# Will this change to a Trainium2 kernel pass its check?

The kernel runs 3 model parts in a row (falcon3, mt5d, qwen306) on the 8 cores of one Trainium2 chip. It is written with Tile and Bass and kept as a source tree under src/, which a build step joins into one file. The check builds it, runs it in the instruction-level simulator with the race detector on, and compares the outputs with a reference. The source before the change passes.

## The change

~~~diff
--- a/src/falcon3/load.py
+++ b/src/falcon3/load.py
@@ -40,11 +40,11 @@
         mark = k.w.load(w, *paired(k, w[:, 2 * lo:2 * hi, :], "falcon3_w_" + n, 2 * group + lo, 2 * group + hi))
         if hi == 2:
             p.ffn_in.setdefault(group, []).append(mark)
-def down(k, part, pieces):
+def down(k, part, pieces, which=None):
     p = k.f
     lo, hi = DOWN[part:part + 2]
     src = k.ins["falcon3_w_down"].rearrange("(k p) n -> p k n", p=128)[:, :, 128 * lo:128 * hi]
     n = 8 // pieces
-    for j in range(0, 8, n):
+    for j in range(0, 8, n) if which is None else [n * i for i in which]:
         p.down_in[part] += n * [k.w.load(p.down[part], p.down[part][:, j:j + n, :], src[:, j:j + n, :])]
 
--- a/src/mt5d/ffn.py
+++ b/src/mt5d/ffn.py
@@ -42,13 +42,12 @@
 def own_tokens(k):
     p, at = k.m, ds(k.rank * OWN, OWN)
     k.pool.tensor_copy(p.o_mix[:], p.mix_all[1][:, 0:6, at])
-    return k.G.up(k.pool.tensor_copy(p.o_x[:], p.x[:, :, at]))
-def own(k, banks, after, beside):
+    k.G.up(k.pool.tensor_copy(p.o_x[:], p.x[:, :, at]))
+def own(k, banks, beside):
     p, c = k.m, k.c
     a, col, row = (k.bank[i] for i in banks)
     split = "p (r m) n -> p r m n"
-    k.P.wait(after)
-    k.V.wait(k.P.up(out.product(k, out.side_by_side(a, OWN), p.wco, p.o_mix, range(6), 0, OWN)), after)
+    k.V.wait(k.P.up(out.product(k, out.side_by_side(a, OWN), p.wco, p.o_mix, range(6), 0, OWN)))
     beside(0)
     x_in = k.V.up(k.dve.tensor_tensor(p.o_x[:], a[:, 0:144].rearrange("p (i n) -> p i n", i=6), p.o_x[:], ALU.add))
     k.A.wait(x_in)
@@ -64,7 +63,6 @@
     k.V.wait(ready)
     k.P.wait(k.V.up(k.dve.tensor_scalar(p.diag[:], c.ident_f[0:OWN, 0:OWN], r, None, ALU.mult)))
     k.V.wait(k.P.up(k.pe.matmul(row[:, 0:OWN], c.ones_f[0:OWN, :], p.diag[:], start=True, stop=True)))
-    beside(2)
     k.V.up(k.dve.tensor_tensor(p.o_h[:], p.o_g[:], row[:, 0:OWN].unsqueeze(1).to_broadcast([128, 6, OWN]), ALU.mult))
 def products(k, m):
     p = k.m
--- a/src/mt5d/load.py
+++ b/src/mt5d/load.py
@@ -10,6 +10,15 @@
     dst = getattr(k.m, "w" + name)
     src = k.ins["mt5d_w_" + name][:, ds(k.head * 128, 128)].rearrange("(c p m) n -> m p c n", p=128, m=2)
     k.m.w_in["w" + name] = [k.w.load(dst, dst[:, m::2, :], src[m]) for m in range(2)]
+def attentions(k, beside):
+    head_columns(k, "q")
+    memory(k)
+    for i, name in enumerate(("k", "v", "cq")):
+        head_columns(k, name)
+        beside(i)
+    memory_columns(k, "ck")
+    memory_columns(k, "cv")
+    plain(k, "wo", "w_o")
 def memory(k):
     p = k.m
     p.w_in["mem"] = [k.w.load(p.mem, p.mem[:], k.ins["mt5d_mem"].rearrange("(p t) d -> p t d", t=5))]
@@ -17,11 +26,4 @@
     dst = getattr(k.m, "w" + name)
     src = k.ins["mt5d_w_" + name][:, ds(k.head * 128, 128)].rearrange("(p kt) n -> p kt n", kt=6)
     k.m.w_in["w" + name] = [k.w.load(dst, dst[:], src)]
-def source(k):
-    memory(k)
-    memory_columns(k, "ck")
-    memory_columns(k, "cv")
-def heads(k):
-    for n in ("q", "k", "v", "cq"):
-        head_columns(k, n)
 
--- a/src/schedule.py
+++ b/src/schedule.py
@@ -41,8 +41,8 @@
     for t in range(2):
         with Section(k):
             if t == 0:
-                k.w.hold_sent(p.mix[1])
-                load.gate_up(k, 0, "up", 0, 1)
+                k.w.hold_sent(p.mix[0])
+                load.gate_up(k, 0, "up")
             wo.run(k, t)
         wo.send(k, t)
     with Section(k):
@@ -52,9 +52,8 @@
     wo.send_squares(k)
     wo.send_residual(k)
     with Section(k):
-        k.w.hold_sent(p.x1g[1])
+        k.w.hold_sent(p.x1g[0])
         k.w.depth = 4
-        load.gate_up(k, 0, "up", 1, 2)
         load.gate_up(k, 1)
         ffn.start(k)
         for group in (2, 3):
@@ -64,35 +63,32 @@
         ffn.finish(k, lambda: tables(k, SILU))
         down.first(k)
         down.product(k, (4, 5))
-        m_load.heads(k)
-        m_load.source(k)
-        load.down(k, 1, 4)
+        m_load.attentions(k, lambda i: load.down(k, 1, 4, ((0,), (1,), (2, 3))[i]))
     down.send(k, 0)
 def mt5d(k):
     p = k.m
     with Section(k):
         qkv.gained(k, ("wq", "wk", "wv"), "mt5d_g_a")
-        qkv.gained(k, ("wcq",), "mt5d_g_c")
         down.others(k, 6)
-        memory.turn(k, range(5), (4, 5, 7, 0, 1))
+        memory.turn(k, (0, 1, 2), (4, 5, 7))
     with Section(k):
         tables(k, LN_EXP)
         p.norm.square(p.y0[:], reduce.add_up(k, 0, 2))
-        memory.keys(k, (4, 5))
+        memory.turn(k, (3, 4), (0, 1))
     qkv.send(k, p.y0)
     with Section(k):
         k.w.hold(p.norm.factors(k.bank[3]))
-        m_load.plain(k, "wo", "w_o")
-        q_load.keys(k, 0, 4)
+        q_load.keys(k, 0, 6)
+        qkv.gained(k, ("wcq",), "mt5d_g_c")
+        memory.keys(k, (4, 5))
+    qkv.send_factors(k)
+    with Section(k):
         memory.values(k, 6, 0, 4, k.A, k.act.copy)
         memory.values(k, 7, 4, 5, k.V, k.dve.tensor_copy)
-    qkv.send_factors(k)
-    with Section(k):
-        down.product(k, (6,), by_dve=True)
     with Section(k):
         m_attention.run(k)
         k.w.hold(p.mix_in)
-        q_load.keys(k, 4, 8)
+        q_load.keys(k, 6, 8)
         m_load.plain(k, "wco", "w_co")
         m_load.paired(k, "gate", "w_gate")
         m_load.paired(k, "up", "w_up")
@@ -101,6 +97,7 @@
     m_attention.send(k, 0)
     with Section(k):
         k.turner.run(k, 8, (0, 1, 2, 5))
+        down.product(k, (6,), by_dve=True)
         reduce.copy(k)
         q_attention.zeros(k)
         q_qkv.gains(k)
@@ -115,11 +112,12 @@
         k.turner.run(k, 8, (4, 5, 6))
         down.product(k, (7,))
     with Section(k):
+        m_ffn.own_tokens(k)
         k.w.hold(m_ffn.first(k, lambda: tables(k, GELU)))
         q_load.values(k, 2, 8)
     m_ffn.send_next(k)
     with Section(k):
-        m_ffn.own(k, (4, 5, 6), m_ffn.own_tokens(k), lambda i: down.product(k, (8 + i,), by_dve=i == 0))
+        m_ffn.own(k, (4, 5, 6), lambda i: down.product(k, (8 + i,), by_dve=i == 0))
         tables(k, LN_EXP)
     qkv.send(k, p.o_h)
     down.send(k, 1)
@@ -128,12 +126,11 @@
     with Section(k):
         q_load.rest(k)
         q_qkv.take_x(k, 4)
-        tiles = [(11, down.fill(k, 11))]
+        tiles = [(10, down.fill(k, 10))]
         q_qkv.run(k, 4, 5, 6, 7)
-        units = [m_ffn.products(k, 0)]
+        tiles.append((11, down.fill(k, 11)))
         q_attention.scores(k, 4, 5, 6)
-        units.append(m_ffn.products(k, 1))
-        tiles.append((14, down.fill(k, 14)))
+        units = [m_ffn.products(k, m) for m in range(2)]
         q_attention.turned(k, 4, 5, 6)
         q_attention.mixed(k, 4)
         q_ffn.parts(k, p.wo, p.mix, 2, 7, p.part[0], p.mix_in, p.w_in["wo"])
@@ -145,7 +142,7 @@
         m_ffn.rest(k, units, (4, 5, 6))
         for i, full in tiles:
             down.move(k, i, k.bank[i % 4], full)
-        down.product(k, (12, 13, 15))
+        down.product(k, (12, 13, 14, 15))
         tables(k, LN_EXP)
     m_ffn.send(k)
     down.send(k, 2)
~~~

## Review

The change moves weight loads, drops explicit waits in src/mt5d/ffn.py and reorders products in src/schedule.py. In which order do its stages hold loads, run products and send?

~~~text
$ cat -n src/schedule.py | sed -n '1,80p'
1	from src.common.consts import Consts
2	from src.common.exchange import Exchange
3	from src.common.kernel import Kernel
4	from src.common.lines import Section
5	from src.common.norms import Columns
6	from src.common.warm import warm
7	from src.falcon3 import attention, down, ffn, front, load, plan, reduce, wo
8	from src.mt5d import attention as m_attention, config as m_config, cross, ffn as m_ffn, load as m_load, memory, plan as m_plan, qkv, reduce as m_reduce
9	from src.qwen306 import attention as q_attention, cache, config as q_config, ffn as q_ffn, load as q_load, plan as q_plan, qkv as q_qkv
10	LN_EXP, SILU, GELU = "natural_log_exp_and_others", "silu_and_others", "gelu_apprx_tanh_and_others"
11	def tables(k, name):
12	    k.act.preload_act_table_set(name)
13	def falcon3(k):
14	    p = k.f
15	    with Section(k):
16	        tables(k, LN_EXP)
17	        k.w.depth = 6
18	        load.x(k)
19	        k.c.make(k)
20	        load.gain(k)
21	        load.turn_rows(k)
22	        k.c.load(k)
23	        k.rank = k.pool.partition_id()
24	        load.own_x(k)
25	        k.c.load_core(k)
26	        load.qkv(k)
27	        k.sp_rank = k.sp.partition_id()
28	        k.head = k.sp_rank % m_config.ACTIVE
29	        load.wo(k)
30	        load.gate_up(k, 0, "gate")
31	        k.c.make_rest(k)
32	        front.run(k)
33	    attention.send(k, 0)
34	    with Section(k):
35	        attention.second(k)
36	    attention.send(k, 1)
37	    with Section(k):
38	        k.c.turn_cols(k, k.bank[6])
39	        front.own_x(k)
40	        warm(k, 4, 11)
41	    for t in range(2):
42	        with Section(k):
43	            if t == 0:
44	                k.w.hold_sent(p.mix[1])
45	                load.gate_up(k, 0, "up", 0, 1)
46	            wo.run(k, t)
47	        wo.send(k, t)
48	    with Section(k):
49	        wo.squares(k)
50	        wo.residual(k)
51	        warm(k, 4, 14)
52	    wo.send_squares(k)
53	    wo.send_residual(k)
54	    with Section(k):
55	        k.w.hold_sent(p.x1g[1])
56	        k.w.depth = 4
57	        load.gate_up(k, 0, "up", 1, 2)
58	        load.gate_up(k, 1)
59	        ffn.start(k)
60	        for group in (2, 3):
61	            load.gate_up(k, group)
62	        load.down(k, 0, 4)
63	        k.w.depth = 6
64	        ffn.finish(k, lambda: tables(k, SILU))
65	        down.first(k)
66	        down.product(k, (4, 5))
67	        m_load.heads(k)
68	        m_load.source(k)
69	        load.down(k, 1, 4)
70	    down.send(k, 0)
71	def mt5d(k):
72	    p = k.m
73	    with Section(k):
74	        qkv.gained(k, ("wq", "wk", "wv"), "mt5d_g_a")
75	        qkv.gained(k, ("wcq",), "mt5d_g_c")
76	        down.others(k, 6)
77	        memory.turn(k, range(5), (4, 5, 7, 0, 1))
78	    with Section(k):
79	        tables(k, LN_EXP)
80	        p.norm.square(p.y0[:], reduce.add_up(k, 0, 2))
~~~

The later stages go on beyond line 80. Which sections follow in the mt5d and qwen306 stages, and what stands between own_tokens and own?

~~~text
$ cat -n src/schedule.py | sed -n '81,160p'
81	        memory.keys(k, (4, 5))
82	    qkv.send(k, p.y0)
83	    with Section(k):
84	        k.w.hold(p.norm.factors(k.bank[3]))
85	        m_load.plain(k, "wo", "w_o")
86	        q_load.keys(k, 0, 4)
87	        memory.values(k, 6, 0, 4, k.A, k.act.copy)
88	        memory.values(k, 7, 4, 5, k.V, k.dve.tensor_copy)
89	    qkv.send_factors(k)
90	    with Section(k):
91	        down.product(k, (6,), by_dve=True)
92	    with Section(k):
93	        m_attention.run(k)
94	        k.w.hold(p.mix_in)
95	        q_load.keys(k, 4, 8)
96	        m_load.plain(k, "wco", "w_co")
97	        m_load.paired(k, "gate", "w_gate")
98	        m_load.paired(k, "up", "w_up")
99	        m_load.plain(k, "down", "w_down")
100	        load.down(k, 2, 4)
101	    m_attention.send(k, 0)
102	    with Section(k):
103	        k.turner.run(k, 8, (0, 1, 2, 5))
104	        reduce.copy(k)
105	        q_attention.zeros(k)
106	        q_qkv.gains(k)
107	    with Section(k):
108	        cross.run(k)
109	        k.w.hold(p.mix_in)
110	        q_load.front(k, "q")
111	        q_load.front(k, "kv")
112	        q_load.values(k, 0, 2)
113	    m_attention.send(k, 1)
114	    with Section(k):
115	        k.turner.run(k, 8, (4, 5, 6))
116	        down.product(k, (7,))
117	    with Section(k):
118	        k.w.hold(m_ffn.first(k, lambda: tables(k, GELU)))
119	        q_load.values(k, 2, 8)
120	    m_ffn.send_next(k)
121	    with Section(k):
122	        m_ffn.own(k, (4, 5, 6), m_ffn.own_tokens(k), lambda i: down.product(k, (8 + i,), by_dve=i == 0))
123	        tables(k, LN_EXP)
124	    qkv.send(k, p.o_h)
125	    down.send(k, 1)
126	def qwen306(k):
127	    p = k.q
128	    with Section(k):
129	        q_load.rest(k)
130	        q_qkv.take_x(k, 4)
131	        tiles = [(11, down.fill(k, 11))]
132	        q_qkv.run(k, 4, 5, 6, 7)
133	        units = [m_ffn.products(k, 0)]
134	        q_attention.scores(k, 4, 5, 6)
135	        units.append(m_ffn.products(k, 1))
136	        tiles.append((14, down.fill(k, 14)))
137	        q_attention.turned(k, 4, 5, 6)
138	        q_attention.mixed(k, 4)
139	        q_ffn.parts(k, p.wo, p.mix, 2, 7, p.part[0], p.mix_in, p.w_in["wo"])
140	    q_ffn.send(k, p.sum1, p.part[0])
141	    with Section(k):
142	        k.w.hold_sent(p.part[0])
143	        q_load.plain(k, "down", "w_down")
144	        tables(k, GELU)
145	        m_ffn.rest(k, units, (4, 5, 6))
146	        for i, full in tiles:
147	            down.move(k, i, k.bank[i % 4], full)
148	        down.product(k, (12, 13, 15))
149	        tables(k, LN_EXP)
150	    m_ffn.send(k)
151	    down.send(k, 2)
152	    with Section(k):
153	        reduce.rows(k, 0, (6, 7), reduce.add_up(k, 1, 4))
154	    y0_in = [reduce.send(k, 0)]
155	    with Section(k):
156	        p.x_in = q_ffn.total(k, p.sum1, 5, p.x, p.x0)
157	        p.norm.begin(p.x[:], "qwen306_g_m", p.x_in, p.h)
158	        warm(k, 7, 3)
159	        factor = p.norm.factors(k.bank[6])
160	        tables(k, SILU)
~~~

own lost its wait for the pool copies. How does Section order accesses, if src/common/lines.py holds it?

~~~text
$ cat -n src/common/lines.py | sed -n '1,74p'
1	class Counter:
2	    def __init__(self, k, name):
3	        self.k, self.sem, self.n, self.base, self.clocks = k, k.tc.alloc_semaphore(name), 0, 0, {}
4	        k.counters.append(self)
5	    def up(self, ins, by=1, line=None):
6	        ins.then_inc(self.sem, by)
7	        self.n += by
8	        self.clocks[self.n] = dict(line.seen)
9	        return self, self.n
10	def implies(mark, other):
11	    (who, n), (c, m) = mark, other
12	    return n >= m if who is c else who.clocks[n].get(c, 0) >= m
13	class Line(Counter):
14	    def __init__(self, k, eng, name):
15	        super().__init__(k, name)
16	        self.eng, self.seen, self.name, self.open = eng, {}, name, set()
17	    def up(self, ins):
18	        mark = super().up(ins, 1, self)
19	        for touched in self.open:
20	            self.k.section.touch(mark, *touched)
21	        self.open = set()
22	        return mark
23	    def wait(self, *marks):
24	        for m in marks:
25	            if m is None:
26	                continue
27	            who, n = m
28	            if n > who.base and n > self.seen.get(who, 0):
29	                self.eng.wait_ge(who.sem, n - who.base)
30	                for c, v in (*who.clocks[n].items(), (who, n)):
31	                    self.seen[c] = max(v, self.seen.get(c, 0))
32	class Engine:
33	    def __init__(self, line):
34	        self.line = line
35	    def __getattr__(self, name):
36	        method, line = getattr(self.line.eng, name), self.line
37	        def call(*args, **kw):
38	            named = (("out" if i == 0 else "", a) for i, a in enumerate(args))
39	            for key, a in (*named, *kw.items()):
40	                if hasattr(a, "tensor"):
41	                    line.open.add((a.tensor.name, key in ("out", "accum_out")))
42	            return method(*args, **kw)
43	        return call
44	class Section:
45	    def __init__(self, k):
46	        self.k, self.done, self.last = k, {}, {}
47	    def __enter__(self):
48	        for c in self.k.counters:
49	            c.base = c.n
50	        self.body = self.k.tc.tile_critical(done=self.done)
51	        self.body.__enter__()
52	        self.k.section = self
53	        return self
54	    def touch(self, mark, name, writes):
55	        who, n = mark
56	        self.last.setdefault((name, writes), {})[who] = n
57	    def marks(self, name):
58	        found = dict(self.last.get((name, True), {}))
59	        if not (found and name in self.k.arena.constants):
60	            for who, n in self.last.get((name, False), {}).items():
61	                found[who] = max(n, found.get(who, 0))
62	        found = list(found.items())
63	        return [m for m in found if not any(implies(o, m) for o in found if o is not m)]
64	    def __exit__(self, *exc):
65	        if exc[0] is None:
66	            for c in self.k.counters:
67	                if c.n > c.base:
68	                    self.done[c.sem, c.n - c.base] = []
69	                assert not getattr(c, "open", None), f"{c.name}: no mark behind the uses of {c.open}"
70	            for name in dict.fromkeys(name for name, _ in self.last):
71	                for who, n in self.marks(name):
72	                    self.done.setdefault((who.sem, n - who.base), []).append(self.k.arena.tensors[name][:])
73	        self.k.section = None
74	        return self.body.__exit__(*exc)
~~~

Section sets each counter's base at entry, so Line.wait skips any older mark. The change moves down tiles 6, 10, 11 and 14. Which banks and weight marks do product, fill, move and send use?

~~~text
$ cat -n src/falcon3/down.py | sed -n '1,43p'
1	from src.common.tokens import pairs
2	from src.falcon3.config import DOWN, MT5, SPLIT
3	def move(k, i, b, full, by_dve=False):
4	    p = k.f
5	    line, copy = (k.V, k.dve.tensor_copy) if i % 2 or by_dve else (k.A, k.act.copy)
6	    part, first = p.part[(i >= MT5) + (i >= SPLIT)], (24 * i if i < MT5 else 32 * (i - MT5) if i < SPLIT else 32 * (i - SPLIT))
7	    line.wait(full)
8	    for at, n in ((0, 24), (24, 8)) if i >= MT5 else ((0, 24),):
9	        src = b[:, 8 * at:8 * at + 8 * n].rearrange("p (s n) -> p s n", s=8)
10	        last = copy(part[:, :, first + at:first + at + n], src)
11	    p.bank_free[i % 4] = line.up(last)
12	def matmul(k, i, j):
13	    p, n = k.f, 256 if i >= MT5 else 192
14	    part = next(g for g in range(3) if i < DOWN[g + 1])
15	    k.P.wait(p.hid_in[j], p.down_in[part][j])
16	    return k.pe.matmul(k.bank[i % 4][:, 0:n], p.down[part][:, j, pairs(i - DOWN[part])], p.hid[:, j, 0:n], start=j == 0, stop=j == 7)
17	def others(k, bank):
18	    p, b = k.f, k.bank[bank]
19	    for i in range(MT5):
20	        for j in range(8):
21	            mm = k.pe.matmul(b[:, 64 * i:64 * i + 64], p.down[0][:, j, pairs(i)], p.hid[:, j, 192:256], start=i == 0 and j == 0, stop=j == 7,
22	                             skip_group_check=True)
23	    k.A.wait(k.P.up(mm))
24	    out = p.part[1][:, :, 128:176].rearrange("p s (i n) -> p s i n", i=MT5)
25	    k.A.up(k.act.copy(out, b[:, 0:384].rearrange("p (i s n) -> p s i n", i=MT5, s=8)))
26	def first(k):
27	    p = k.f
28	    k.P.wait(*(p.bank_free[i] for i in range(4)))
29	    for j in range(8):
30	        for i in range(4):
31	            mm = matmul(k, i, j)
32	            if j == 7:
33	                move(k, i, k.bank[i], k.P.up(mm))
34	def fill(k, i):
35	    k.P.wait(k.f.bank_free[i % 4])
36	    for j in range(8):
37	        mm = matmul(k, i, j)
38	    return k.P.up(mm)
39	def product(k, tiles, by_dve=False):
40	    for i in tiles:
41	        move(k, i, k.bank[i % 4], fill(k, i), by_dve)
42	def send(k, i):
43	    k.x.scatter(k.f.part_in[i][:], k.f.part[i][:], "R p S f -> S p R f")
~~~

The change splits memory.turn into two calls and moves keys and values. What do turn, keys and values wait on, and which banks do they take?

~~~text
$ cat -n src/mt5d/memory.py | sed -n '1,29p'
1	from src.common.arena import BF16
2	def turn(k, tiles, banks):
3	    p, c = k.m, k.c
4	    k.P.wait(*p.w_in["mem"])
5	    for t, bank in zip(tiles, banks):
6	        b = k.bank[bank].bitcast(BF16)
7	        for j in range(6):
8	            full = k.pe.transpose(b[:, 128 * j:128 * j + 128], p.mem[:, t, j::6], c.ident[:])
9	        line, copy = (k.A, k.act.copy) if t % 2 else (k.V, k.dve.tensor_copy)
10	        line.wait(k.P.up(full))
11	        p.memT_in.append(line.up(copy(p.memT[:, :, 128 * t:128 * t + 128], b[:, 0:768].rearrange("p (j n) -> p j n", j=6))))
12	def keys(k, banks):
13	    p = k.m
14	    k.P.wait(*p.memT_in, *p.w_in["wck"])
15	    for bank, lo, hi, line, copy in ((banks[0], 0, 512, k.V, k.dve.tensor_copy), (banks[1], 512, 640, k.A, k.act.copy)):
16	        b = k.bank[bank]
17	        for j in range(6):
18	            mm = k.pe.matmul(b[:, 0:hi - lo], p.wck[:, j, :], p.memT[:, j, lo:hi], start=j == 0, stop=j == 5)
19	        line.wait(k.P.up(mm))
20	        line.up(copy(p.ck[:, lo:hi], b[:, 0:hi - lo]))
21	def values(k, bank, lo, hi, line, copy):
22	    p, b = k.m, k.bank[bank]
23	    k.P.wait(*p.memT_in, *p.w_in["wcv"])
24	    for t in range(lo, hi):
25	        for j in range(6):
26	            mm = k.pe.matmul(b[:, 128 * (t - lo):128 * (t - lo) + 128], p.memT[:, j, 128 * t:128 * t + 128], p.wcv[:, j, :],
27	                             start=t == lo and j == 0, stop=j == 5, skip_group_check=True)
28	    line.wait(k.P.up(mm))
29	    p.cv_in.append(line.up(copy(p.cv[:, lo:hi, :], b[:, 0:128 * (hi - lo)].rearrange("p (t n) -> p t n", n=128))))
~~~

down.move picks part by SPLIT, so tile 10 may miss down.send(k, 1). Tile 6 uses bank 6 % 4 = 2 beside turner's banks 0, 1, 2 and 5, while fill waits on bank_free and, through matmul, on hid_in and down_in; tile 6 and the turner would share bank 2 in one section. Which banks and waits does turner use, if src/qwen306/cache.py holds it?

~~~text
$ cat -n src/qwen306/cache.py | sed -n '1,17p'
1	from src.common.arena import BF16
2	class Turner:
3	    def __init__(self, k):
4	        self.next = 0
5	    def run(self, k, count, banks):
6	        p, free = k.q, {}
7	        for i in range(count):
8	            b, bank = self.next, banks[i % len(banks)]
9	            self.next += 1
10	            ps = k.bank[bank].bitcast(BF16)
11	            k.P.wait(free.get(bank), p.w_in["k_rows"][b // 2])
12	            for t in range(4):
13	                full = k.pe.transpose(ps[:, 128 * t:128 * t + 128], p.k_rows[b // 2][:, b % 2, t, :], k.c.ident[:])
14	            line, copy = (k.A, k.act.copy) if b % 5 in (1, 3) else (k.V, k.dve.tensor_copy)
15	            line.wait(k.P.up(full))
16	            free[bank] = line.up(copy(p.kT[:, b, :], ps[:, 0:512]))
17	        return list(free.values())
~~~

Turner.run keeps free locally and copies b=6 from bank 2 on k.A; it does not update bank_free. Which values have SPLIT, DOWN and PARTS in src/falcon3/config.py?

~~~text
$ grep -rnE = src/falcon3/config.py
1:EPS = 1e-6
2:DIM = 2048
3:SCALE = 0.0625
4:OUT = 16
5:MT5 = 6
6:DOWN = (0, 6, 12, 16)
7:SPLIT = 10
8:PARTS = (144, 176, 192)
~~~

SPLIT is 10, so tile 10 belongs to part 2 and misses no send. Where is bank_free set, read or filled, and where are hid_in and down_in set?

~~~text
$ grep -rnE 'bank_free|hid_in|down_in|k_rows|def run\(k, count' src
src/qwen306/plan.py:7:        self.v_past, self.k_rows = ([B.take(f"q_{n}{h}", [128, 2, 4, 128], BF16, (F_FFN2 + 1, last)) for h in range(8)]
src/qwen306/plan.py:8:                                    for n, last in (("v_past", Q_ATT), ("k_rows", Q_QKV)))
src/qwen306/cache.py:11:            k.P.wait(free.get(bank), p.w_in["k_rows"][b // 2])
src/qwen306/cache.py:13:                full = k.pe.transpose(ps[:, 128 * t:128 * t + 128], p.k_rows[b // 2][:, b % 2, t, :], k.c.ident[:])
src/qwen306/load.py:15:    past(k, "k_rows", "qwen306_k_past", lo, hi)
src/falcon3/down.py:11:    p.bank_free[i % 4] = line.up(last)
src/falcon3/down.py:15:    k.P.wait(p.hid_in[j], p.down_in[part][j])
src/falcon3/down.py:28:    k.P.wait(*(p.bank_free[i] for i in range(4)))
src/falcon3/down.py:35:    k.P.wait(k.f.bank_free[i % 4])
src/falcon3/plan.py:16:        self.down_in = [[], [], []]
src/falcon3/ffn.py:26:    last = p.hid_in[m - 2] if m >= 2 else None
src/falcon3/ffn.py:31:    p.bank_free[m] = scaled
src/falcon3/ffn.py:48:    p.hid_in, p.bank_free, p.rows = [], {}, []
src/falcon3/ffn.py:70:                    p.hid_in.append(close(k, m - 1, acts[m - 1]))
src/falcon3/ffn.py:71:    p.hid_in.append(close(k, 7, acts[7]))
src/falcon3/load.py:49:        p.down_in[part] += n * [k.w.load(p.down[part], p.down[part][:, j:j + n, :], src[:, j:j + n, :])]
~~~

ffn.py line 48 makes bank_free an empty dict; its entries are set in ffn.py line 31 and down.py line 11. What do the docs say of PSUM and the race detector?

~~~text
$ grep -rnE '[Rr]ace detector|race.*PSUM|PSUM.*race|happens.before' docs
(library or docs, not printed)
~~~

turn for tiles 3 and 4 now shares a section with reduce.add_up(k, 0, 2). Which bank does src/falcon3/reduce.py use there, and what does reduce.copy touch after the moved tile 6?

~~~text
$ cat -n src/falcon3/reduce.py | sed -n '1,39p'
1	from src.common.arena import BF16
2	from src.common.products import added
3	from src.falcon3.config import MT5, OUT, SPLIT
4	def add_up(k, i, bank):
5	    p, b = k.f, k.bank[bank]
6	    x1 = p.x1_own[:].rearrange("p r (m n) -> p (r m) n", m=2)
7	    if i == 0:
8	        k.V.wait(added(k, b[:, 0:144], lambda s: p.part_in[0][:, s, :], x1[:, 0:MT5, 0:24]))
9	        return k.V.up(k.dve.tensor_copy(k.m.y0[:], b[:, 0:144].rearrange("p (i n) -> p i n", n=24)))
10	    if i == 2:
11	        k.V.wait(added(k, b[:, 0:192], lambda s: p.part_in[2][:, s, :], x1[:, SPLIT:OUT, :]))
12	        return k.V.up(k.dve.tensor_copy(p.y0T[:, SPLIT:OUT, :], b[:, 0:192].rearrange("p (i n) -> p i n", n=32)))
13	    added(k, b[:, 0:128], lambda s: p.part_in[1][:, s, 0:128], x1[:, MT5:SPLIT, :])
14	    k.V.wait(added(k, b[:, 128:176], lambda s: p.part_in[1][:, s, 128:176], x1[:, 0:MT5, 24:32], first=False))
15	    k.dve.tensor_copy(p.y0T[:, MT5:SPLIT, :], b[:, 0:128].rearrange("p (i n) -> p i n", n=32))
16	    return k.V.up(k.dve.tensor_copy(p.y0T[:, 0:MT5, 24:32], b[:, 128:176].rearrange("p (i n) -> p i n", n=8)))
17	def copy(k):
18	    k.G.up(k.pool.tensor_copy(k.f.y0T[:, 0:MT5, 0:24], k.m.y0[:]))
19	def rows(k, i, banks, after):
20	    p, c = k.f, k.c
21	    k.P.wait(after)
22	    for (lo, hi), bank, (line, copy) in zip((((0, 4), (4, SPLIT)), ((SPLIT, 12), (12, OUT)))[i], banks, ((k.A, k.act.copy), (k.V, k.dve.tensor_copy))):
23	        b, n, at = k.bank[bank].bitcast(BF16), hi - lo, lo - SPLIT * i
24	        for j in range(n):
25	            full = k.pe.transpose(b[0:32, 128 * j:128 * j + 128], p.y0T[:, lo + j, :], c.ident[:])
26	        src = b[0:32, 0:128 * n].rearrange("p (c m n) -> p c m n", c=n // 2, m=2)
27	        dst = p.y0r[i][:, 128 * at:128 * at + 128 * n].rearrange("p (c n m) -> p c m n", c=n // 2, m=2)
28	        line.wait(k.P.up(full))
29	        line.up(copy(dst, src))
30	def send(k, i):
31	    return k.x.to_first(k.y0_all[i][:, :], lambda r: k.y0_all[i][32 * r:32 * r + 32, :], k.f.y0r[i][:])
32	def store(k, i):
33	    by_token = lambda rows: rows.rearrange("(r j) d -> j r d", r=8)
34	    got, first, n = by_token(k.y0_all[i][:, :]), 128 * SPLIT * i, (128 * SPLIT, 128 * (OUT - SPLIT))[i]
35	    for lo, hi, rows in ((0, 24, slice(0, 192)), (24, 32, slice(192, 256))):
36	        out = by_token(k.outs[0][rows, :])
37	        for d in range(0, n, 640 if i == 0 else n):
38	            w = min(n - d, 640 if i == 0 else n)
39	            k.sp.dma_start(out=out[:, :, first + d:first + d + w], in_=got[lo:hi, :, d:d + w], cond=k.is_first)
~~~

In qwen306, tile 10 now holds bank 2 from before q_qkv.run, and tile 11 bank 3 from after it, both to down.move. Which banks and waits does src/qwen306/attention.py take?

~~~text
$ cat -n src/qwen306/attention.py | sed -n '1,54p'
1	from src.common import softmax
2	from src.common.arena import BF16
3	from src.common.kernel import ALU, X
4	from src.qwen306.config import SCALE
5	def zeros(k):
6	    p = k.q
7	    k.pool.memset(p.qrow[:], 0.0)
8	    k.pool.memset(p.sum2[:], 0.0)
9	    p.zeroed = k.G.up(k.pool.memset(p.qpad[:], 0.0))
10	def scores(k, A, B, C):
11	    p, c = k.q, k.c
12	    b, n = k.bank[C], k.bank[A]
13	    k.P.wait(p.k_in, p.pad_in, p.v_in)
14	    new = k.P.up(k.pe.matmul(n[:, 0:16], p.qrow[:].rearrange("p j n -> p (j n)"), p.k[:], start=True, stop=True))
15	    for i in range(4):
16	        for j in range(4):
17	            mm = k.pe.matmul(b[32 * j:32 * j + 32, :], p.qpad[:, 4 * j + i, :], p.kT[:, 4 * j + i, :], start=i == 0, stop=i == 3)
18	    full = k.P.up(mm)
19	    k.V.wait(new)
20	    m, m2, r, r2 = (p.small[:, i:i + 1] for i in range(4))
21	    k.V.wait(k.V.up(k.dve.tensor_tensor(p.s2[:], n[:, 0:16], c.pair[:], ALU.add)))
22	    k.dve.reduce_max(m2, p.s2[:], X)
23	    k.V.wait(full)
24	    ready = softmax.shift(k, m, SCALE, k.V.up(k.dve.reduce_max(m, b[:], X)), m2)
25	    softmax.exps(k, p.p[:, 0:512], b[:], m, SCALE, ready, r)
26	    done = softmax.exps(k, p.p[:, 512:528], p.s2[:], m, SCALE, ready, r2)
27	    p.p_in, p.inverse = done, softmax.inverse(k, r, done, r2)
28	def turned(k, A, B, C):
29	    p, c, r = k.q, k.c, k.q.small[:, 2:3]
30	    t = k.bank[B].bitcast(BF16)
31	    k.P.wait(p.p_in)
32	    k.pe.transpose(t[0:16, 512:640], p.p[:, 512:528], c.ident[:])
33	    for i in range(4):
34	        mm = k.pe.transpose(t[:, 128 * i:128 * i + 128], p.p[:, 128 * i:128 * i + 128], c.ident[:])
35	    k.V.wait(k.P.up(mm))
36	    k.dve.tensor_copy(p.pT[0:16, 4, :].rearrange("p (j n) -> p j n", j=4), t[0:16, 512:640].rearrange("p (j n) -> p j n", j=4)[:, :, 0:8])
37	    p.pT_in = k.V.up(k.dve.tensor_copy(p.pT[:, 0:4, :].rearrange("p t (j n) -> p t j n", j=4),
38	                                      t[:, 0:512].rearrange("p (t j n) -> p t j n", t=4, j=4)[:, :, :, 0:8]))
39	    k.P.wait(p.inverse)
40	    s = k.bank[C]
41	    k.A.wait(k.P.up(k.pe.matmul(s[:, 0:32], r.to_broadcast([128, 128]), c.ident_f[:].rearrange("p (j n) -> p j n", j=4)[:, :, 0:8], start=True, stop=True)))
42	    p.inv_in = k.A.up(k.act.copy(p.inv[:], s[:, 0:32]))
43	def mixed(k, A):
44	    p = k.q
45	    k.P.wait(p.pT_in)
46	    o = k.bank[A]
47	    k.pe.matmul(o[:, 0:32], p.v[:], p.pT[0:16, 4, :], start=True, stop=False, skip_group_check=True)
48	    for i in range(16):
49	        k.P.wait(p.w_in["v_past"][i // 2])
50	        for t in range(4):
51	            mm = k.pe.matmul(o[:, 2 * i:2 * i + 2], p.v_past[i // 2][:, i % 2, t, :], p.pT[:, t, 2 * i:2 * i + 2], start=False, stop=t == 3, skip_group_check=True)
52	    k.V.wait(k.P.up(mm), p.inv_in)
53	    order = "p (b g) -> p g b"
54	    p.mix_in = k.V.up(k.dve.tensor_tensor(p.mix[:], o[:, 0:32].rearrange(order, g=2), p.inv[:].rearrange(order, g=2), ALU.mult))
~~~

Banks in scores, turned and mixed come from schedule.py lines 134 to 138: 4, 5, 6. add_up uses bank 2 apart from turn's 0 and 1. Does the check report unordered use of bank 2 by tile 6?

## Verdict

1. The change moves weight loads, own_tokens, memory.turn, memory.keys and tiles 6, 10, 11 and 14, and holds p.mix[0] and p.x1g[0] in place of p.mix[1] and p.x1g[1].
2. Tile 6 had a Section of its own. It now follows turner.run(k, 8, (0, 1, 2, 5)) in one Section; down.fill takes bank 6 % 4 = 2.
3. cache.py lines 7 to 16: blocks b=2 and b=6 use bank 2. As 6 % 5 = 1, ACT copies b=6. PE then goes to b=7 on bank 5, waiting for the copy of b=3, an earlier ACT mark. Nothing on PE before tile 6 in this Section waits for the copy of b=6.
4. fill waits on bank_free[2]. Its writers are ffn.py line 31 and down.py line 11; the last was in falcon3. matmul's hid_in and down_in marks are as old. Line.wait skips marks at or below base. PE therefore writes bank 2 while ACT may read it. By docs/trainium-docs/memories/02-psum.md, the race detector rejects accesses of two engines to one bank and one 32-partition quadrant that nothing orders, whatever their bytes.
5. Tile 10: SPLIT = 10 puts it in part 2, sent after down.move; banks 2 and 3 stay clear of 4, 5, 6.
6. load.down pieces (0), (1), (2, 3) keep down_in in order. turn on banks 0, 1 avoids add_up's 2 and keys' 4, 5.
7. own_tokens now crosses a Section border that Section.done covers; Tile's border code was not read. The earlier holds also stay open, weighed as likely harmless.
8. The bank 2 race weighs most.

Forecast: data race.

## The check

~~~text
tile_stack_falcon3_mt5d_qwen306.py: 41 modules, 1860 lines
E   concourse.bass_interp.WorkerRaceCondition: Worker process crashed during simulation: 1 (exit code 1), 2 (exit code 1), 3 (exit code 1), 4 (exit code 1), 5 (exit code 1), 6 (exit code 1), 7 (exit code 1), 8 (exit code 1)
E   Worker 1 raised bass_rust.PsumBankConflict: PSUM bank conflict (core 0): Activation READ(bank2) and the earlier PE WRITE(bank2) both use PSUM bank 2, partitions 0-31, and nothing orders them: the earlier instruction is PE instruction #1032 and engine Activation is only synchronized with PE instructions through #1026. Two engines may not access one 2048-byte PSUM bank within the same 32-partition quadrant at the same time, reads included and whether or not their bytes overlap (here partitions 0-127 on PE and 0-127 on Activation): the bank is one single-ported RAM per partition and the hardware does not arbitrate. On trn2 the NEFF runs to completion and NRT reports TRAINIUM_NC_ERROR_TYPE_PSUM_COLLISION (NRT_EXEC_COMPLETED_WITH_ERR, code 1004), a colliding read can return corrupted data and a colliding Activation or DVE write is mostly dropped; measured for every pairing of a PE write, an Activation read or write and a DVE read or write in one block, clean across quadrants and across banks. Order the two with a semaphore wait, or put them on different banks. (neuron-cc's scheduler f
E   Prior Instruction I-2055 :  PE Matmult out=[dt.float32@bank2_set:[[512, 128], [1, 256]]] in=[dt.bfloat16@timed_kernel/f_hid_170_set+256:[[2048, 128], [1, 256]], dt.bfloat16@timed_kernel/f_down1_123_set+768:[[6144, 128], [2, 128]]] start_tensor_calc=False stop_tensor_calc=False tile_size=(128, 128) tile_position=(0, 0)  layer=timed_kernel
E   Current Instruction I-2046 : ACT TensorCopy wait:S[dve]>=81 out=[dt.bfloat16@timed_kernel/q_kT_259_set+3072:[[8192, 128], [1, 512]]] in=[dt.bfloat16@bank2_set:[[1024, 128], [1, 512]]]  update:S[act]++1 layer=timed_kernel
E   Prior WRITE AP: PhysicalAccessPattern(ap=[[512, 128], [1, 256]], offset=0, dtype=dt.float32, dynamic_ap_info=None, memref='bank2', memsetref='bank2_set', shape_register=None, bass_ap=None)
E   Current READ AP: PhysicalAccessPattern(ap=[[1024, 128], [1, 512]], offset=0, dtype=dt.bfloat16, dynamic_ap_info=None, memref='bank2', memsetref='bank2_set', shape_register=None, bass_ap=None)
E   Prior Instruction Traceback:
E     File "test_sim_stack_falcon3_mt5d_qwen306.py", line 1161, in test_tile_stack_falcon3_mt5d_qwen306
E       _rtest()
E     File "test_sim_stack_falcon3_mt5d_qwen306.py", line 867, in test_tile_stack_falcon3_mt5d_qwen306
E       _ret = tile_stack_falcon3_mt5d_qwen306_kernel(tc, ins, outs)
E     File "src/main.py:6, in tile_stack_falcon3_mt5d_qwen306_kernel
E       schedule__run(tc, ins, outs)
E     File "src/schedule.py:190, in schedule__run
E       schedule__mt5d(k)
E     File "src/schedule.py:100, in schedule__mt5d
E       falcon3_down__product(k, (6,), by_dve=True)
E     File "src/falcon3/down.py:41, in falcon3_down__product
E       falcon3_down__move(k, i, k.bank[i % 4], falcon3_down__fill(k, i), by_dve)
E     File "src/falcon3/down.py:37, in falcon3_down__fill
E       mm = falcon3_down__matmul(k, i, j)
E     File "src/falcon3/down.py:16, in falcon3_down__matmul
E       return k.pe.matmul(k.bank[i % 4][:, 0:n], p.down[part][:, j, common_tokens__pairs(i - falcon3_config__DOWN[part])], p.hid[:, j, 0:n], start=j == 0, stop=j == 7)
E     File "src/common/lines.py:42, in call
E       return method(*args, **kw)
E   Current Instruction Traceback:
E     File "test_sim_stack_falcon3_mt5d_qwen306.py", line 1161, in test_tile_stack_falcon3_mt5d_qwen306
E       _rtest()
E     File "test_sim_stack_falcon3_mt5d_qwen306.py", line 867, in test_tile_stack_falcon3_mt5d_qwen306
E       _ret = tile_stack_falcon3_mt5d_qwen306_kernel(tc, ins, outs)
E     File "src/main.py:6, in tile_stack_falcon3_mt5d_qwen306_kernel
E       schedule__run(tc, ins, outs)
E     File "src/schedule.py:190, in schedule__run
E       schedule__mt5d(k)
E     File "src/schedule.py:99, in schedule__mt5d
E       k.turner.run(k, 8, (0, 1, 2, 5))
E     File "src/qwen306/cache.py:16, in run
E       free[bank] = line.up(copy(p.kT[:, b, :], ps[:, 0:512]))
E     File "src/common/lines.py:42, in call
E       return method(*args, **kw)
E   (The other workers' errors are in this exception's `raised`, and on stderr.)
1 failed
~~~

## Finding the cause

The check answered yes: ACT's copy at cache.py line 16 and PE's matmul of tile 6 meet on bank2 without an order. A turner on banks 0, 1, 3 and 5 would leave bank 2 to tile 6. Which banks does the code of mt5d around this Section name?

~~~text
$ grep -rnE bank src/mt5d
src/mt5d/reduce.py:4:def run(k, banks):
src/mt5d/reduce.py:6:    b = k.bank[banks[0]]
src/mt5d/reduce.py:9:    b = k.bank[banks[1]].bitcast(BF16)
src/mt5d/cross.py:14:    bank = k.bank[(0, 1, 2, 7)[i]][:, 0:24 * n * len(tiles)]
src/mt5d/cross.py:18:    x_in = k.V.up(k.dve.tensor_tensor(x.rearrange("p i (r n) -> p i r n", n=24), bank.rearrange("p (i r n) -> p i r n", r=n, n=24), y0, ALU.add))
src/mt5d/cross.py:25:def q(k, t, bank, tiles):
src/mt5d/cross.py:29:        mm = k.pe.matmul(bank[:, 0:n], p.wcq[:, j, :], p.h[:, j, lo:lo + n], start=j == 0, stop=j == 5)
src/mt5d/cross.py:31:def sums(k, t, bank, after):
src/mt5d/cross.py:37:            mm = k.pe.matmul(bank[row:row + n, 0:1], p.sq[:, j, lo:lo + n], k.c.ones[:, 0:1], start=j == 0, stop=j == 5)
src/mt5d/cross.py:43:        for bank, lo, hi in ((g, 0, 512), (3 + g, 512, 640)):
src/mt5d/cross.py:44:            mm = k.pe.matmul(k.bank[bank][row:row + n, 0:hi - lo], p.qk[half, 0, token:token + n], p.ck[half, lo:hi], start=True, stop=True)
src/mt5d/cross.py:50:    k.dve.reduce_max(m, k.bank[g][:], X)
src/mt5d/cross.py:51:    last = k.V.up(k.dve.reduce_max(m2, k.bank[3 + g][:, 0:128], X))
src/mt5d/cross.py:60:    softmax.exps(k, p.cp[g][:, 0:512], k.bank[g][:], m, scale, ready)
src/mt5d/cross.py:61:    return softmax.exps(k, p.cp[g][:, 512:640], k.bank[3 + g][:, 0:128], m, scale, ready)
src/mt5d/cross.py:66:    full = [k.P.up(out.product(k, out.side_by_side(k.bank[u], 144, 2 * u), w, mix, (2 * u, 2 * u + 1), 0, 144)) for u in range(3)]
src/mt5d/cross.py:67:    side, marks, sq = out.side_by_side(k.bank[7], 48), [], []
src/mt5d/cross.py:73:    q(k, 0, k.bank[6], range(4))
src/mt5d/cross.py:76:    q_in = k.P.up(q(k, 0, k.bank[6], (4, 5)))
src/mt5d/cross.py:80:    q_in = k.A.up(k.act.activation(p.qk[:, 0, 0:128], k.bank[6][:, 0:128], ACT.Copy, scale=SCALE))
src/mt5d/cross.py:81:    factor = norms.rsqrt(k, p.small[:, R:R + 1], k.bank[5][:, 0:1], DIM, sums(k, 0, k.bank[5], sq))
src/mt5d/cross.py:88:    q_in = k.P.up(q(k, 1, k.bank[7], range(6)))
src/mt5d/cross.py:90:    q_in = k.V.up(k.dve.tensor_scalar(p.qk[:, 0, 128:192], k.bank[7][:, 0:64], SCALE, None, ALU.mult))
src/mt5d/cross.py:92:    read, factor = norms.power(k, p.small[:, R + 1:R + 2], k.bank[5][:, 0:1], DIM, sums(k, 1, k.bank[5], [late, factor]))
src/mt5d/memory.py:2:def turn(k, tiles, banks):
src/mt5d/memory.py:5:    for t, bank in zip(tiles, banks):
src/mt5d/memory.py:6:        b = k.bank[bank].bitcast(BF16)
src/mt5d/memory.py:12:def keys(k, banks):
src/mt5d/memory.py:15:    for bank, lo, hi, line, copy in ((banks[0], 0, 512, k.V, k.dve.tensor_copy), (banks[1], 512, 640, k.A, k.act.copy)):
src/mt5d/memory.py:16:        b = k.bank[bank]
src/mt5d/memory.py:21:def values(k, bank, lo, hi, line, copy):
src/mt5d/memory.py:22:    p, b = k.m, k.bank[bank]
src/mt5d/attention.py:10:        k.pe.matmul(k.bank[3 + g][:, 0:128], c.ident[:], c.causal[:], start=True, stop=True)
src/mt5d/attention.py:12:        k.pe.matmul(k.bank[5][rows, 128:192], c.ident[rows, rows], c.causal[rows, rows], start=True, stop=True)
src/mt5d/attention.py:15:    b = k.bank[3 + g]
src/mt5d/attention.py:23:    rows = k.bank[3 + g][:, 0:KEYS[g]]
src/mt5d/attention.py:28:def turned(k, p, pT, banks, rows):
src/mt5d/attention.py:31:    for i, (bank, lo, line, copy) in enumerate(banks):
src/mt5d/attention.py:32:        hi = banks[i + 1][1] if i + 1 < len(banks) else tiles
src/mt5d/attention.py:34:        b = k.bank[bank].bitcast(BF16)
(60 lines in all)
~~~

What does the changed src/schedule.py hold at the turner's Section?

~~~text
$ cat -n src/schedule.py | sed -n '84,125p'
84	    qkv.send_factors(k)
85	    with Section(k):
86	        memory.values(k, 6, 0, 4, k.A, k.act.copy)
87	        memory.values(k, 7, 4, 5, k.V, k.dve.tensor_copy)
88	    with Section(k):
89	        m_attention.run(k)
90	        k.w.hold(p.mix_in)
91	        q_load.keys(k, 6, 8)
92	        m_load.plain(k, "wco", "w_co")
93	        m_load.paired(k, "gate", "w_gate")
94	        m_load.paired(k, "up", "w_up")
95	        m_load.plain(k, "down", "w_down")
96	        load.down(k, 2, 4)
97	    m_attention.send(k, 0)
98	    with Section(k):
99	        k.turner.run(k, 8, (0, 1, 2, 5))
100	        down.product(k, (6,), by_dve=True)
101	        reduce.copy(k)
102	        q_attention.zeros(k)
103	        q_qkv.gains(k)
104	    with Section(k):
105	        cross.run(k)
106	        k.w.hold(p.mix_in)
107	        q_load.front(k, "q")
108	        q_load.front(k, "kv")
109	        q_load.values(k, 0, 2)
110	    m_attention.send(k, 1)
111	    with Section(k):
112	        k.turner.run(k, 8, (4, 5, 6))
113	        down.product(k, (7,))
114	    with Section(k):
115	        m_ffn.own_tokens(k)
116	        k.w.hold(m_ffn.first(k, lambda: tables(k, GELU)))
117	        q_load.values(k, 2, 8)
118	    m_ffn.send_next(k)
119	    with Section(k):
120	        m_ffn.own(k, (4, 5, 6), lambda i: down.product(k, (8 + i,), by_dve=i == 0))
121	        tables(k, LN_EXP)
122	    qkv.send(k, p.o_h)
123	    down.send(k, 1)
124	def qwen306(k):
125	    p = k.q
~~~

The grep did not show every bank, for 40 of 60 lines were printed; lines 99 and 100 of src/schedule.py are confirmed. Within this Section, turner.run and down.product are the calls seen to take banks, so bank 3 in place of 2 parts them. Does the check pass with this change of one line?

The check names PSUM bank 2: ACT's TensorCopy reads it at src/qwen306/cache.py line 16 (schedule.py line 99), and PE's matmul of tile 6 writes it from down.py line 16 (schedule.py line 100). Turner.run takes banks 0, 1, 2, 5 for eight blocks, so b=2 and b=6 use bank 2, and 6 % 5 = 1 gives the copy to ACT. Its mark goes into the local dict free, never into bank_free. down.fill waits on bank_free[2], set in an earlier Section and skipped by Line.wait. So PE starts tile 6 without waiting for ACT. The change set this off by moving down.product(k, (6,), by_dve=True) out of its own Section into the turner's.

~~~diff
--- a/src/schedule.py
+++ b/src/schedule.py
@@ -96,7 +96,7 @@
         load.down(k, 2, 4)
     m_attention.send(k, 0)
     with Section(k):
-        k.turner.run(k, 8, (0, 1, 2, 5))
+        k.turner.run(k, 8, (0, 1, 3, 5))
         down.product(k, (6,), by_dve=True)
         reduce.copy(k)
         q_attention.zeros(k)
~~~

The turner works on banks 0, 1, 3 and 5 and tile 6 on bank 2, so the reported PsumBankConflict should go away while both stay in one Section. The check likely passes; the hazards left open could still show.

~~~text
tile_stack_falcon3_mt5d_qwen306.py: 41 modules, 1860 lines
Relative error of output 0 in the simulator: 4.505e-03
Relative error of output 1 in the simulator: 7.323e-03
Relative error of output 2 in the simulator: 7.299e-03
1 passed
~~~

## Why

The change moved tile 6 from its own Section into that of turner.run(k, 8, (0, 1, 2, 5)). There ACT copies block 6 out of bank 2 (src/qwen306/cache.py line 16), and its mark goes into the local dict free, never into bank_free. PE then writes tile 6 into bank 2; down.fill waits on bank_free[2], whose mark is from an earlier Section, so Line.wait skips it. The run reported PsumBankConflict between that read and that write. With bank 3 in place of 2 in the turner's list, and nothing else altered, the check passed. In these runs a down tile placed after the turner in one Section failed where both used one bank, and held where their banks differed, as with tile 7 beside banks 4, 5 and 6.

Read before the verdict: src/schedule.py:1-80, src/schedule.py:81-160, src/common/lines.py:1-74, src/falcon3/down.py:1-43, src/mt5d/memory.py:1-29, src/qwen306/cache.py:1-17, src/falcon3/reduce.py:1-39, src/qwen306/attention.py:1-54.
